# Will this change to a Trainium2 kernel pass its check?

The kernel runs 3 model parts in a row (gemma1b, dsv2, olmo1) on the 8 cores of one Trainium2 chip. It is written with Tile and Bass and kept as a source tree under src/, which a build step joins into one file. The check builds it, runs it in the instruction-level simulator with the race detector on, and compares the outputs with a reference. The source before the change passes.

## The change

~~~diff
--- a/src/common/stream.py
+++ b/src/common/stream.py
@@ -1,8 +1,9 @@
 class Stream:
-    DEPTH = 8
+    DEPTH, PARTS = 8, 2
     def __init__(self, tc):
         self.tc, self.turn = tc, 0
         self.sems = [tc.alloc_semaphore(f"stream{i}") for i in range(self.DEPTH)]
+        self.parts = [tc.alloc_semaphore(f"part{i}") for i in range(self.PARTS)]
         self.left, self.ticks, self.need = tc.alloc_semaphore("left"), 0, 0
     def sent(self, lanes, pause=()):
         with lanes.section("sent", list(pause[:1])) as s:
@@ -26,6 +27,17 @@
             for tensor, source, *dst in loads:
                 queue.dma_start(dst[0] if dst else tensor[:], source).then_inc(sem, 16)
         self.turn += 1
+    def trickle(self, tensor, source, dst):
+        queue, n = self.tc.nc.sync, source.shape[1]
+        with self.tc.tile_critical(name="trickle", done={(self.parts[i], 16 * len(range(i, n, self.PARTS))): [tensor[:]] for i in range(self.PARTS)}):
+            if self.need:
+                queue.wait_ge(self.left, self.need)
+                self.need = 0
+            for k in range(n):
+                part = self.parts[k % self.PARTS]
+                if k >= self.PARTS:
+                    queue.wait_ge(part, 16 * (k // self.PARTS))
+                queue.dma_start(dst[:, k : k + 1, :], source[:, k : k + 1, :]).then_inc(part, 16)
     def run(self, batches):
         for loads in batches:
             self.batch(*loads)
--- a/src/schedule.py
+++ b/src/schedule.py
@@ -103,6 +103,9 @@
     with Round(tc, [g.sumsa0[:], g.sumsa1[:], d.yall0[:], d.yall1[:], d.latall[:]]) as r:
         r.scatter(0, g.parta0[:])
         r.scatter(1, g.parta1[:])
+        stream.sent(env.lanes)
+        stream.gate()
+        stream.trickle(*lifts[0])
         g_ffn.lift_piece(env, g, 0, 4)
         nc.scalar.preload_act_table_set(LOG_EXP)
         g_fold.run(env, g, False, d.y0a)
@@ -112,7 +115,7 @@
         r.gather(4, d.lat[:])
         stream.sent(env.lanes)
         stream.gate()
-        stream.run([load] for load in lifts[:3])
+        stream.run([load] for load in lifts[1:3])
         nc.scalar.preload_act_table_set(GELU)
         g_ffn.lift_piece(env, g, 4, 7, banks=(3, 4, 6))
         d_ffn.prepare(env, d.up1)
@@ -135,6 +138,9 @@
         r.scatter(1, d.part0[:])
         d_mix.products(env, d, 1)
         r.scatter(2, d.part1[:])
+        stream.sent(env.lanes)
+        stream.gate()
+        stream.trickle(*d_layer.lift_loads(env, d)[3])
         g_ffn.lower_piece(env, g, 0, 4)
         d_attn_out.run(env, d, False)
         r.gather(3, d.h2a[:])
@@ -149,10 +155,9 @@
 def dsv2_ffn(env, d, g, o):
     stream = env.stream
     stream.gate()
-    stream.batch(d_layer.lift_loads(env, d)[3])
     stream.run(d_layer.lower_loads(env, d))
     more = o_layer.loads(env, o)
-    stream.batch(more["k"][0])
+    stream.run((more["k"][:1], more["k"][1:2]))
     env.nc.scalar.preload_act_table_set(LOG_EXP)
     g_fold.start(env, g, True)
     d_ffn.pack_more(env, d)
@@ -176,14 +181,15 @@
         d_ffn.lift_piece(env, d, 3, 5)
         nc.scalar.preload_act_table_set(LOG_EXP)
         d_fold.first(env, d)
+        o_cache.run(env, o, 0)
         o_entry.start(env, o, d.y1t)
-        o_cache.run(env, o, 0)
+        o_cache.run(env, o, 1)
         o_entry.finish(env, o)
         r.gather(1, o.h[:])
         r.scatter(5, d.y1t[:, :, 0:6].rearrange("p (s n) t -> p s n t", s=8))
         env.stream.sent(env.lanes, [o.pause])
         env.stream.gate()
-        env.stream.run((more["qkv"][2:], more["k"][1:], more["v"], more["wo"]))
+        env.stream.run((more["qkv"][2:], more["k"][2:], more["v"], more["wo"]))
         o_scores.prepare(env, o)
         nc.scalar.preload_act_table_set(SILU)
         d_ffn.lift_piece(env, d, 5, 6)
@@ -192,7 +198,7 @@
         o_token.run(env, o)
         d_ffn.lower_piece(env, d, 4, 9)
         r.scatter(3, d.partb0[:])
-        for chunk in (1, 2, 3):
+        for chunk in (2, 3):
             o_cache.run(env, o, chunk)
         d_ffn.lower_piece(env, d, 9, 14, o_scores.products(env, o, each=4))
         o_scores.weights(env, o)
~~~

## Review

The diff adds a method trickle to the class Stream with two new semaphores, and calls it twice from src/schedule.py. From the first hunk: how do sent, gate, batch and run in src/common/stream.py wait and count?

~~~text
$ cat -n src/common/stream.py | sed -n '1,60p'
1	class Stream:
2	    DEPTH = 8
3	    def __init__(self, tc):
4	        self.tc, self.turn = tc, 0
5	        self.sems = [tc.alloc_semaphore(f"stream{i}") for i in range(self.DEPTH)]
6	        self.left, self.ticks, self.need = tc.alloc_semaphore("left"), 0, 0
7	    def sent(self, lanes, pause=()):
8	        with lanes.section("sent", list(pause[:1])) as s:
9	            s.pool.up(self.tc.nc.gpsimd.nop())
10	            for t in pause:
11	                self.tc.nc.gpsimd.wait_ge(s.pool.sem, s.pool.n)
12	                s.pool.up(self.tc.nc.gpsimd.memset(t[:], 0.0))
13	            self.tc.nc.gpsimd.nop().then_inc(self.left, 1)
14	        self.ticks += 1
15	    def gate(self):
16	        self.need = self.ticks
17	    def batch(self, *loads, queue=None):
18	        queue = queue or self.tc.nc.sync
19	        sem = self.sems[self.turn % self.DEPTH]
20	        loads = list(loads)
21	        tensors = list({id(load[0]): load[0] for load in loads}.values())
22	        with self.tc.tile_critical(name=f"load{self.turn}", done={(sem, 16 * len(loads)): [t[:] for t in tensors]}):
23	            if self.need:
24	                queue.wait_ge(self.left, self.need)
25	                self.need = 0
26	            for tensor, source, *dst in loads:
27	                queue.dma_start(dst[0] if dst else tensor[:], source).then_inc(sem, 16)
28	        self.turn += 1
29	    def run(self, batches):
30	        for loads in batches:
31	            self.batch(*loads)
32	def pieces(tensor, source, cuts, dst=None):
33	    dst = tensor[:] if dst is None else dst
34	    edges = [0, *cuts, source.shape[1]]
35	    return [(tensor, source[:, a:z, :], dst[:, a:z, :]) for a, z in zip(edges, edges[1:])]
~~~

Lines 19 to 28 showed batch rotating eight semaphores with a done count of 16 per load, restarting at each batch; gate makes the next batch wait on left. Lines 7 to 14 showed sent adding 1 to left on gpsimd. From the hunks of src/schedule.py: which rounds, pieces and stream calls surround the two trickles?

~~~text
$ cat -n src/schedule.py | sed -n '76,155p'
76	        setup.load_rest(nc, env.ins, env.c, t)
77	        g_mix.run(env, g)
78	        r.scatter(1, g.yhead0[:])
79	        r.scatter(2, g.yhead1[:])
80	        stream.sent(env.lanes)
81	        stream.gate()
82	        stream.batch(lifts[2])
83	        g_attn_out.run(env, g)
84	        r.gather(3, g.h20[:])
85	        r.gather(4, g.h21[:])
86	        stream.sent(env.lanes, [g.pause])
87	        r.gather(5, g.h2c[:])
88	        setup.fill_rest(nc, env.lanes, env.arena, env.c, t)
89	def gemma_ffn(env, g, d):
90	    stream = env.stream
91	    stream.gate()
92	    down0, down1 = g_layer.lower_loads(env, g)
93	    more = d_layer.attention_loads(env, d)
94	    stream.run(([more["w_kv"]], down0, down1, [more["w_q"]], [more["w_lift"]], more["w_o"]))
95	    d_ffn.prepare(env, d.gate0, d.gate1, d.up0)
96	    d_keys.prepare(env, d)
97	    keys = d_layer.fold_kv(env, d, lambda i: range(3 * i - 12, 3 * i - 9) if i >= 4 else ())
98	    queries = d_layer.fold_q(env, d, lambda i: (i - 2,) if 2 <= i < 8 else range(6, 9) if i == 8 else ())
99	    g_ffn.first(env, g, keys, queries)
100	def dsv2_attention(env, d, g, o):
101	    nc, tc, stream = env.nc, env.tc, env.stream
102	    lifts = d_layer.lift_loads(env, d)
103	    with Round(tc, [g.sumsa0[:], g.sumsa1[:], d.yall0[:], d.yall1[:], d.latall[:]]) as r:
104	        r.scatter(0, g.parta0[:])
105	        r.scatter(1, g.parta1[:])
106	        g_ffn.lift_piece(env, g, 0, 4)
107	        nc.scalar.preload_act_table_set(LOG_EXP)
108	        g_fold.run(env, g, False, d.y0a)
109	        r.gather(2, d.y0a[:, :FOLDED, :])
110	        r.gather(3, d.y0a[:, FOLDED:, :])
111	        d_latent.run(env, d)
112	        r.gather(4, d.lat[:])
113	        stream.sent(env.lanes)
114	        stream.gate()
115	        stream.run([load] for load in lifts[:3])
116	        nc.scalar.preload_act_table_set(GELU)
117	        g_ffn.lift_piece(env, g, 4, 7, banks=(3, 4, 6))
118	        d_ffn.prepare(env, d.up1)
119	        d_ffn.prepare_lower(env, d)
120	        nc.scalar.preload_act_table_set(LOG_EXP)
121	        d_queries.squares(env, d)
122	        d_queries.products(env, d, 0)
123	        d_queries.products(env, d, 1)
124	        d_queries.turn(env, d)
125	        d_keys.rotary(env, d)
126	        d_keys.run(env, d)
127	    env.nc.gpsimd.tensor_copy(env.c.y0t[:, :, :OWN], d.y0a[:])
128	    d_scores.run(env, d)
129	def dsv2_out(env, d, g, o):
130	    stream = env.stream
131	    with Round(env.tc, [d.sumsx[:], d.sums0[:], d.sums1[:], d.hall2a[:], d.hall2b0[:], d.hall2b1[:], g.sumsb[:]]) as r:
132	        d_mix.start(env, d)
133	        r.scatter(0, d.partx[:])
134	        d_mix.products(env, d, 0)
135	        r.scatter(1, d.part0[:])
136	        d_mix.products(env, d, 1)
137	        r.scatter(2, d.part1[:])
138	        g_ffn.lower_piece(env, g, 0, 4)
139	        d_attn_out.run(env, d, False)
140	        r.gather(3, d.h2a[:])
141	        g_ffn.lower_piece(env, g, 4, 9)
142	        r.scatter(6, g.partb[:])
143	        d_attn_out.run(env, d, True)
144	        r.gather(4, d.h2b0[:])
145	        r.gather(5, d.h2b1[:])
146	        stream.sent(env.lanes, [g.pause, g.pause])
147	        env.nc.scalar.preload_act_table_set(SILU)
148	        d_ffn.gates(env, d)
149	def dsv2_ffn(env, d, g, o):
150	    stream = env.stream
151	    stream.gate()
152	    stream.batch(d_layer.lift_loads(env, d)[3])
153	    stream.run(d_layer.lower_loads(env, d))
154	    more = o_layer.loads(env, o)
155	    stream.batch(more["k"][0])
~~~

From the done argument at src/common/stream.py line 22: where does the library define tile_critical and the handling of done?

~~~text
$ grep -rnE 'def tile_critical|done\b.*sem|sem_clear|critical.*done|done.*critical' lib/concourse
(library or docs, not printed)
~~~

Lines 103 to 147 of src/schedule.py showed the first trickle after scatter 1 and before g_ffn.lift_piece, the second before lower_piece, inside open Rounds. The grep pointed to lib/concourse/tile_rust.pyi lines 673 and 849. What does tile_critical promise on clearing and on reuse of a semaphore?

~~~text
$ cat -n lib/concourse/tile_rust.pyi | sed -n '845,924p'
(library or docs, not printed)
~~~

From lift_loads and the k loads in src/schedule.py lines 102 and 155: which tiles do they fill, and where do the plans place those tiles?

~~~text
$ grep -rnE 'def lift_loads|lift_loads|w_lift|up0|up1|gate0|gate1|\bk0\b|"k"|more\[' src
src/olmo1/layer.py:8:        "k": [(t, k[:, CHUNK // 2 * i : CHUNK // 2 * (i + 1), :], wide(t)) for i, t in enumerate((m.k0, m.k1, m.k2, m.k3))],
src/olmo1/cache.py:6:    keys = (m.k0, m.k1, m.k2, m.k3)[chunk]
src/olmo1/scores.py:7:    keys = (m.k0, m.k1, m.k2, m.k3)
src/main.py:10:        "dsv2_w_q": columns, "dsv2_w_lift": columns, "dsv2_w_o": rows,
src/gemma1b/layer.py:8:def lift_loads(env, m):
src/gemma1b/layer.py:10:    return (m.gate, rows(env, "w_gate")), (m.up0, up[:, :LATE, :]), (m.up1, up[:, LATE:, :])
src/gemma1b/plan.py:9:    "up0": (W + 37632, [128, 4, 864], BF16),
src/gemma1b/plan.py:10:    "up1": (W + 44544, [128, 5, 864], BF16),
src/gemma1b/ffn.py:11:        lambda i, k: m.up0[:, k, AT[i] : AT[i] + ROWS[i]] if k < LATE else m.up1[:, k - LATE, AT[i] : AT[i] + ROWS[i]],
src/gemma1b/ffn.py:24:    uses = [m.hall0, m.hall1, m.gate, m.up0, m.up1, m.down0, m.down1, m.act, m.hida, m.parta0, m.parta1, *b[:7]]
src/gemma1b/ffn.py:30:        s.release(m.hall0, m.hall1, m.gate, m.up0, m.up1, m.act, *b[:3])
src/gemma1b/ffn.py:35:    with lanes.section("gemma.lift", [m.hallc, m.gate, m.up0, m.up1, m.act, m.hidb, *b[: min(3, last - first)]]) as s:
src/schedule.py:69:        lifts = g_layer.lift_loads(env, g)
src/schedule.py:94:    stream.run(([more["w_kv"]], down0, down1, [more["w_q"]], [more["w_lift"]], more["w_o"]))
src/schedule.py:95:    d_ffn.prepare(env, d.gate0, d.gate1, d.up0)
src/schedule.py:102:    lifts = d_layer.lift_loads(env, d)
src/schedule.py:118:        d_ffn.prepare(env, d.up1)
src/schedule.py:152:    stream.batch(d_layer.lift_loads(env, d)[3])
src/schedule.py:155:    stream.batch(more["k"][0])
src/schedule.py:173:        env.stream.run((more["qkv"][:1], more["qkv"][1:2]))
src/schedule.py:186:        env.stream.run((more["qkv"][2:], more["k"][1:], more["v"], more["wo"]))
src/dsv2/layer.py:7:    loads = {name: (w, rows(env, name)) for w, name in ((m.wkv, "w_kv"), (m.wq, "w_q"), (m.lift, "w_lift"))}
src/dsv2/layer.py:38:def lift_loads(env, m):
src/dsv2/layer.py:40:    for name, tensors in (("w_gate", (m.gate0, m.gate1)), ("w_up", (m.up0, m.up1))):
src/dsv2/plan.py:8:    "gate0": (W + 116480, [128, 5568], BF16),
src/dsv2/plan.py:9:    "gate1": (W + 127616, [128, 5568], BF16),
src/dsv2/plan.py:10:    "up0": (W, [128, 5568], BF16),
src/dsv2/plan.py:11:    "up1": (W + 11136, [128, 5568], BF16),
src/dsv2/ffn.py:14:        *(lambda i, k, w=w: w[k // 8][:, 684 * (k % 8) + 128 * i : 684 * (k % 8) + 128 * i + 128] for w in ((m.gate0, m.gate1), (m.up0, m.up1))),
src/dsv2/ffn.py:34:    with env.lanes.section("dsv2.gates", [m.ha, m.gate0, m.gate1, m.lit, m.hida, bank]) as s:
src/dsv2/ffn.py:36:        nc.scalar.wait_ge(s.pe.sem, s.pe.up(_products(nc, bank, m, (m.gate0, m.gate1))))
src/dsv2/ffn.py:42:        nc.vector.wait_ge(s.pe.sem, s.pe.up(_products(nc, bank, m, (m.up0, m.up1))))
src/dsv2/ffn.py:60:    with env.lanes.section("dsv2.lift", [m.hb0, m.hb1, m.gate0, m.gate1, m.up0, m.up1, m.act, m.hidb, *banks, *middle[0]]) as s:
~~~

Lines 849 to 855 of tile_rust.pyi gave a signature and no rule on clearing, so that stays open. The src grep showed gate0 at W + 116480 and up1 at W + 11136 in src/dsv2/plan.py. Which other tiles there share the bytes of gate0 and up1?

~~~text
$ cat -n src/dsv2/plan.py | sed -n '1,75p'
1	from src.common.arena import BF16, CONST, F32, WEIGHT as W, WORK as A
2	TABLE = {
3	    "wkv": (W + 69312, [128, 16, 576], BF16),
4	    "wq": (W + 87744, [128, 16, 384], BF16),
5	    "wqr": (W + 100032, [128, 9, 128], BF16),
6	    "lift": (W + 104128, [128, 4, 512], BF16),
7	    "wo": (W + 108224, [128, 2, 2048], BF16),
8	    "gate0": (W + 116480, [128, 5568], BF16),
9	    "gate1": (W + 127616, [128, 5568], BF16),
10	    "up0": (W, [128, 5568], BF16),
11	    "up1": (W + 11136, [128, 5568], BF16),
12	    "down0": (W + 22272, [128, 6, 1024], BF16),
13	    "down1": (W + 34560, [128, 6, 1024], BF16),
14	    "wkr": (A + 25152, [128, 9, 128], BF16),
15	    "wtmp": (A + 39712, [128, 2, 576], F32),
16	    "y0a": (CONST + 5536, [128, 9, 32], BF16),
17	    "yall0": (W + 138752, [128, 8, 5, 32], BF16),
18	    "yall1": (W + 141312, [128, 8, 4, 32], BF16),
19	    "sqall": (W + 143360, [128, 9, 256], BF16),
20	    "rsq": (A + 53952, [128, 2], F32),
21	    "xga": (A + 13280, [128, 16, 6], F32),
22	    "xgb": (A + 13664, [128, 16, 26], F32),
23	    "sq": (A + 15328, [128, 9, 32], BF16),
24	    "sqa": (A + 15328, [128, 16, 6], BF16),
25	    "sqb": (A + 15520, [128, 16, 26], BF16),
26	    "lv": (A + 13280, [128, 4, 256], BF16),
27	    "rs": (A + 17376, [128, 32], F32),
28	    "lat": (A + 17504, [128, 5, 32], BF16),
29	    "latg": (A + 17824, [128, 4, 32], F32),
30	    "lsq": (A + 18336, [128, 4, 32], BF16),
31	    "lrs": (A + 18592, [128, 32], F32),
32	    "mixa": (A + 18720, [128, 2, 48], BF16),
33	    "mixb": (A + 18912, [128, 2, 208], BF16),
34	    "latall": (A + 29920, [128, 8, 5, 32], BF16),
35	    "q": (A + 32480, [128, 3, 256], BF16),
36	    "kn": (A + 34016, [128, 2, 256], BF16),
37	    "kr": (A + 16352, [128, 2, 256], BF16),
38	    "v": (A + 36064, [128, 2, 256], BF16),
39	    "t": (A + 47008, [128, 2, 256], F32),
40	    "kt": (A + 20736, [128, 2, 256], F32),
41	    "sm": (W + 146944, [128, 4, 256], F32),
42	    "st": (A + 53888, [128, 16], F32),
43	    "p": (W + 138752, [128, 4, 256], BF16),
44	    "inv": (W + 140800, [128, 2, 256], F32),
45	    "pt": (W + 144896, [128, 2, 2, 256], BF16),
46	    "partx": (A + 37088, [128, 8, 16, 6], BF16),
47	    "part0": (A + 38624, [128, 8, 8, 26], BF16),
48	    "part1": (A + 41952, [128, 8, 8, 26], BF16),
49	    "sumsx": (A + 22848, [128, 8, 16, 6], BF16),
50	    "sums0": (A + 24384, [128, 8, 8, 26], BF16),
51	    "sums1": (A + 27712, [128, 8, 8, 26], BF16),
52	    "x1": (A + 32480, [128, 16, 32], F32),
53	    "h2a": (A + 16352, [128, 16, 6], BF16),
54	    "h2b0": (A + 16544, [128, 8, 26], BF16),
55	    "h2b1": (A + 16960, [128, 8, 26], BF16),
56	    "hall2a": (A + 3328, [128, 8, 16, 6], BF16),
57	    "hall2b0": (A + 4864, [128, 8, 8, 26], BF16),
58	    "hall2b1": (A + 8192, [128, 8, 8, 26], BF16),
59	    "ha": (A + 17504, [128, 16, 48], BF16),
60	    "hb0": (A + 37088, [128, 8, 208], BF16),
61	    "hb1": (A + 40416, [128, 8, 208], BF16),
62	    "act": (A + 34560, [128, 3, 208], F32),
63	    "lit": (A + 20736, [128, 288], F32),
64	    "hida": (A + 19744, [128, 6, 48], BF16),
65	    "hidb": (A, [128, 6, 208], BF16),
66	    "parta": (A + 23232, [128, 8, 16, 6], BF16),
67	    "sumsa": (A + 24768, [128, 8, 16, 6], BF16),
68	    "partb0": (A + 37920, [128, 8, 8, 26], BF16),
69	    "partb1": (A + 41248, [128, 8, 8, 26], BF16),
70	    "sumsb0": (A + 44576, [128, 8, 8, 26], BF16),
71	    "sumsb1": (A + 47904, [128, 8, 8, 26], BF16),
72	    "y1t": (A + 51232, [128, 16, 32], BF16),
73	    "nat0": (A + 23232, [128, 1024], BF16),
74	    "nat1": (A + 20736, [128, 1024], BF16),
75	}
~~~

From src/gemma1b/plan.py lines 9 and 10 in the grep: which gemma tiles cover W + 116480 to W + 127616, where gate0 now arrives before lift_piece 0 to 4, and W + 11136 to W + 22272, where up1 arrives?

~~~text
$ cat -n src/gemma1b/plan.py | sed -n '1,70p'
1	from src.common.arena import BF16, CONST, F32, WEIGHT as W, WORK as A
2	TABLE = {
3	    "wk0": (W, [128, 4, 256], BF16),
4	    "wk1": (W + 2048, [128, 5, 256], BF16),
5	    "wv": (W + 4608, [128, 9, 256], BF16),
6	    "wq": (W + 9216, [128, 9, 256], BF16),
7	    "wo": (W + 13824, [128, 2, 1152], BF16),
8	    "gate": (W + 22080, [128, 9, 864], BF16),
9	    "up0": (W + 37632, [128, 4, 864], BF16),
10	    "up1": (W + 44544, [128, 5, 864], BF16),
11	    "down0": (W + 53184, [128, 7, 640], BF16),
12	    "down1": (W + 62144, [128, 7, 512], BF16),
13	    "xo": (A, [128, 1152], BF16),
14	    "xt": (A + 2304, [128, 9, 48], F32),
15	    "sq": (A + 4032, [128, 9, 48], BF16),
16	    "xg": (A + 4896, [128, 9, 48], F32),
17	    "rs": (A + 49600, [128, 48], F32),
18	    "kprod": (A + 6624, [128, 4, 48], F32),
19	    "ksq": (A + 7392, [128, 2, 48], BF16),
20	    "krs": (A + 7584, [128, 48], F32),
21	    "kvo": (A + 7776, [128, 4, 48], BF16),
22	    "kvall": (A + 8160, [128, 8, 4, 48], BF16),
23	    "xgo": (A + 11232, [128, 9, 48], BF16),
24	    "xq": (W + 69312, [128, 2, 1152], BF16),
25	    "sqq": (W + 73920, [128, 9, 192], BF16),
26	    "xgq": (A + 20544, [128, 9, 192], BF16),
27	    "vt": (A + 47008, [128, 2, 384], BF16),
28	    "v": (A + 43168, [128, 3, 256], BF16),
29	    "qprod": (A + 15168, [128, 4, 192], F32),
30	    "qsq": (A + 18240, [128, 2, 192], BF16),
31	    "rq": (A + 19008, [128, 2], F32),
32	    "rs2": (A + 19072, [128, 48], F32),
33	    "pause": (W + 79744, [128, 1024], BF16),
34	    "qt": (A + 19776, [128, 2, 192], BF16),
35	    "sm": (A + 20544, [128, 2, 384], F32),
36	    "p": (A + 23616, [128, 2, 384], BF16),
37	    "inv": (A + 25152, [128, 192], F32),
38	    "qraw": (A + 25920, [128, 2, 192], F32),
39	    "kraw": (A + 27456, [128, 2, 48], F32),
40	    "pt": (A + 28224, [128, 3, 192], BF16),
41	    "st": (A + 29376, [128, 16], F32),
42	    "mix": (A + 29440, [128, 2, 192], BF16),
43	    "yhead0": (A + 15168, [128, 8, 5, 24], BF16),
44	    "yhead1": (A + 17088, [128, 8, 4, 24], BF16),
45	    "ysums0": (A + 49792, [128, 8, 5, 24], BF16),
46	    "ysums1": (A + 51712, [128, 8, 4, 24], BF16),
47	    "t": (A + 30208, [128, 9, 48], F32),
48	    "h20": (A + 31936, [128, 5, 32], BF16),
49	    "h21": (A + 32256, [128, 4, 32], BF16),
50	    "h2c": (A + 32512, [128, 9, 16], BF16),
51	    "x1": (A + 45280, [128, 9, 32], F32),
52	    "x1b": (CONST + 1920, [128, 9, 16], F32),
53	    "hall0": (A + 32800, [128, 8, 5, 32], BF16),
54	    "hall1": (A + 35360, [128, 8, 4, 32], BF16),
55	    "hallc": (A + 37408, [128, 8, 9, 16], BF16),
56	    "act": (A, [128, 3, 256], F32),
57	    "hida": (A + 3072, [128, 7, 256], BF16),
58	    "hidb": (A + 52096, [128, 7, 128], BF16),
59	    "parta0": (A + 6912, [128, 8, 5, 32], BF16),
60	    "parta1": (A + 9472, [128, 8, 4, 32], BF16),
61	    "partb": (A, [128, 8, 9, 16], BF16),
62	    "sumsa0": (A + 20544, [128, 8, 5, 32], BF16),
63	    "sumsa1": (A + 23104, [128, 8, 4, 32], BF16),
64	    "sumsb": (A + 49792, [128, 8, 9, 16], BF16),
65	    "fold": (A + 11520, [128, 9, 32], F32),
66	    "fsq": (A + 12672, [128, 9, 32], BF16),
67	    "nat": (A + 20736, [128, 1152], BF16),
68	}
~~~

From k[1:2], now loaded in dsv2_ffn by the diff at line 155: where does src/olmo1/plan.py place its tiles, and which file builds sections and releases tiles?

~~~text
$ grep -rnE '\(W \+|\(W,|^W =|def section|def release|def open|def tile|def place|\.place\(|\.release\(|\.enter\(|tile_critical|alloc_semaphore' src
src/olmo1/output.py:20:def place(every):
src/olmo1/plan.py:3:    **{f"k{i}": (W + 71424 + 6144 * i, [128, 24, 128], BF16) for i in range(4)},
src/olmo1/plan.py:4:    "v": (W + 46848, [128, 96, 128], BF16),
src/olmo1/plan.py:5:    "wq": (W + 96000, [128, 16, 256], BF16),
src/olmo1/plan.py:6:    "wk": (W + 104192, [128, 16, 256], BF16),
src/olmo1/plan.py:7:    "wv": (W + 138752, [128, 16, 256], BF16),
src/olmo1/plan.py:8:    "wo0": (W + 112384, [128, 8, 256], BF16),
src/olmo1/plan.py:9:    "wo1": (W + 146944, [128, 8, 256], BF16),
src/olmo1/plan.py:10:    "pause": (W + 112384, [128, 1024], BF16),
src/main.py:15:def tile_stack_gemma1b_dsv2_olmo1_kernel(tc, ins, outs):
src/gemma1b/output.py:11:def place(every):
src/gemma1b/plan.py:3:    "wk0": (W, [128, 4, 256], BF16),
src/gemma1b/plan.py:4:    "wk1": (W + 2048, [128, 5, 256], BF16),
src/gemma1b/plan.py:5:    "wv": (W + 4608, [128, 9, 256], BF16),
src/gemma1b/plan.py:6:    "wq": (W + 9216, [128, 9, 256], BF16),
src/gemma1b/plan.py:7:    "wo": (W + 13824, [128, 2, 1152], BF16),
src/gemma1b/plan.py:8:    "gate": (W + 22080, [128, 9, 864], BF16),
src/gemma1b/plan.py:9:    "up0": (W + 37632, [128, 4, 864], BF16),
src/gemma1b/plan.py:10:    "up1": (W + 44544, [128, 5, 864], BF16),
src/gemma1b/plan.py:11:    "down0": (W + 53184, [128, 7, 640], BF16),
src/gemma1b/plan.py:12:    "down1": (W + 62144, [128, 7, 512], BF16),
src/gemma1b/plan.py:24:    "xq": (W + 69312, [128, 2, 1152], BF16),
src/gemma1b/plan.py:25:    "sqq": (W + 73920, [128, 9, 192], BF16),
src/gemma1b/plan.py:33:    "pause": (W + 79744, [128, 1024], BF16),
src/gemma1b/ffn.py:30:        s.release(m.hall0, m.hall1, m.gate, m.up0, m.up1, m.act, *b[:3])
src/schedule.py:42:    t = setup.place(nc, env.arena)
src/schedule.py:175:        r.to_rank0(6, g.nat[:48, :], g_output.place(y0))
src/schedule.py:207:        r.to_rank0(7, d.nat0[:32, :], g_output.place(y1[0]))
src/schedule.py:211:        r.to_rank0(8, d.nat1[:32, :], g_output.place(y1[1]))
src/schedule.py:213:        r.to_rank0(9, o.y[:48, :], o_output.place(o.rows))
src/common/stream.py:5:        self.sems = [tc.alloc_semaphore(f"stream{i}") for i in range(self.DEPTH)]
src/common/stream.py:6:        self.left, self.ticks, self.need = tc.alloc_semaphore("left"), 0, 0
src/common/stream.py:22:        with self.tc.tile_critical(name=f"load{self.turn}", done={(sem, 16 * len(loads)): [t[:] for t in tensors]}):
src/common/order.py:64:        self.ctx = self.tc.tile_critical(name=self.name, done=self.done)
src/common/order.py:71:    def release(self, *tensors):
src/common/order.py:108:        self.sets = [{e: tc.alloc_semaphore(f"lane_{e}{i}") for e in ENGINES} for i in range(self.RING)]
src/common/order.py:109:    def section(self, name, uses):
src/common/setup.py:23:def place(nc, arena):
src/dsv2/plan.py:3:    "wkv": (W + 69312, [128, 16, 576], BF16),
src/dsv2/plan.py:4:    "wq": (W + 87744, [128, 16, 384], BF16),
(57 lines in all)
~~~

The plans showed gate0 from W + 116480 clear of the gemma rows, up1 ending at W + 22272 and so overlapping gate from W + 22080 by 192 bytes, and k1 (W + 77568 to W + 83712) over g.pause (W + 79744). From src/common/order.py line 64: which semaphores does a section take for done?

~~~text
$ cat -n src/common/order.py | sed -n '40,119p'
40	        self.known, self.marks = {}, [{}]
41	    def learn(self, sem, count):
42	        for line in self.section.lines.values():
43	            if line.sem is sem:
44	                seen = {**(line.marks[count] if count <= line.n else {}), line: count}
45	                self.known |= {other: max(n, self.known.get(other, 0)) for other, n in seen.items()}
46	    def touch(self, ins, operands):
47	        self.order[ins.ins.name] = at = len(self.order)
48	        self.open += [(at, x.tensor.name) for x in operands if hasattr(x, "tensor")]
49	    def up(self, ins):
50	        ins.then_inc(self.sem, 1)
51	        self.n += 1
52	        at = self.order.get(ins.ins.name, -1)
53	        self.last |= {name: self.n for i, name in self.open if i <= at}
54	        self.open = [(i, name) for i, name in self.open if i > at]
55	        self.marks.append({**self.known, self: self.n})
56	        return self.n
57	class Section:
58	    def __init__(self, tc, engines, name, sems, uses):
59	        self.tc, self.engines, self.name, self.uses, self.done = tc, engines, name, list(uses), {}
60	        self.lines = {e: Line(self, sems[e]) for e in ENGINES}
61	        self.early = set()
62	    def __enter__(self):
63	        self.pe, self.act, self.dve, self.pool = self.lines.values()
64	        self.ctx = self.tc.tile_critical(name=self.name, done=self.done)
65	        self.ctx.__enter__()
66	        self.engines.section = self
67	        return self
68	    def free(self, line, count, *tensors):
69	        self.done.setdefault((line.sem, count), []).extend(t[:] for t in tensors)
70	        self.early |= {id(t) for t in tensors}
71	    def release(self, *tensors):
72	        for line in self.lines.values():
73	            if line.n:
74	                self.free(line, line.n, *tensors)
75	    def warm(self):
76	        self.pool.up(self.tc.nc.gpsimd.nop())
77	    def tick(self, line):
78	        engine = getattr(self.engines, next(ENGINES[e] for e in ENGINES if self.lines[e] is line))
79	        engine.wait_ge(line.sem, line.n)
80	        line.up(engine.nop())
81	    def _users(self, name):
82	        users = [(line, line.last[name]) for line in self.lines.values() if name in line.last]
83	        users = users or [(line, line.n) for line in self.lines.values() if line.n]
84	        for line, n in users:
85	            if all(line.marks[n].get(other, 0) >= m for other, m in users):
86	                return [(line, n)]
87	        return users
88	    def __exit__(self, *exc):
89	        self.engines.section = None
90	        if exc[0] is None:
91	            for name in ENGINES.values():
92	                getattr(self.engines, name).flush()
93	            named = set(self.done)
94	            for t in self.uses:
95	                for line, n in self._users(t[:].tensor.name) if id(t) not in self.early else ():
96	                    while (line.sem, n) in named and n < line.n:
97	                        n += 1
98	                    self.done.setdefault((line.sem, n), []).append(t[:])
99	            for line in self.lines.values():
100	                assert not line.open, (self.name, line.open)
101	                if line.n:
102	                    self.done.setdefault((line.sem, line.n), [])
103	        return self.ctx.__exit__(*exc)
104	class Lanes:
105	    RING = 4
106	    def __init__(self, tc, engines):
107	        self.tc, self.engines, self.turn = tc, engines, 0
108	        self.sets = [{e: tc.alloc_semaphore(f"lane_{e}{i}") for e in ENGINES} for i in range(self.RING)]
109	    def section(self, name, uses):
110	        sems = self.sets[self.turn % self.RING]
111	        self.turn += 1
112	        return Section(self.tc, self.engines, name, sems, uses)
~~~

Lines 57 to 112 of order.py showed sections rotating four semaphore sets. The earlier library grep pointed to tile_rust.pyi line 673. Does the text there say how done semaphores are cleared and reused?

~~~text
$ cat -n lib/concourse/tile_rust.pyi | sed -n '628,700p'
(library or docs, not printed)
~~~

Lines 671 to 697 of tile_rust.pyi did not say how done semaphores are cleared, so reuse of part0 and part1 stays open. From the hunk that moves o_cache.run(env, o, 1) ahead of o_entry.finish: which tiles and banks does src/olmo1/cache.py use, and what does chunk 1 overwrite?

~~~text
$ cat -n src/olmo1/cache.py | sed -n '1,50p'
1	from src.common.arena import half
2	from src.olmo1.config import CHUNK, HALF
3	BANKS = ((0, 1, 2), (3, 4, 0), (1, 2, 3), (4, 0, 1))
4	def run(env, m, chunk):
5	    nc, c, b = env.nc, env.c, [env.banks[i] for i in BANKS[chunk]]
6	    keys = (m.k0, m.k1, m.k2, m.k3)[chunk]
7	    with env.lanes.section("olmo.cache", [keys, c.ident, *b]) as s:
8	        pe, act, dve = s.pe, s.act, s.dve
9	        freed = []
10	        for g, at in enumerate(range(0, CHUNK, 8)):
11	            bank = half(b[g % len(b)])
12	            if g >= len(b):
13	                line, count = freed[g - len(b)]
14	                nc.tensor.wait_ge(line.sem, count)
15	            for i in range(8):
16	                end = nc.tensor.transpose(bank[:, 128 * i : 128 * i + 128], keys[:, at + i, :], c.ident[:, :])
17	            full = pe.up(end)
18	            order = lambda ap, names: ap.rearrange(f"p ({names} s) -> p b j h s", b=4, j=2, h=2, s=HALF)
19	            dst, got = order(keys[:, at : at + 8, :].rearrange("p n e -> p (n e)"), "b h j"), order(bank[:, :], "b j h")
20	            if (g + chunk) % 2:
21	                nc.vector.wait_ge(pe.sem, full)
22	                freed.append((dve, dve.up(nc.vector.tensor_copy(dst, got))))
23	            else:
24	                nc.scalar.wait_ge(pe.sem, full)
25	                freed.append((act, act.up(nc.scalar.copy(dst, got))))
~~~

Lines 3 to 25 of cache.py showed chunk 1 rewriting k1 in place through banks 3, 4 and 0, held by its section. Since k1 covers g.pause and lies inside wkv, and trickle indexes dst and source by rows: where is each pause written, who reads wkv, and what shapes does lift_loads pass?

~~~text
$ grep -rnE 'pause|m\.wkv|tensors|sent\(|def rows|reshape|alloc_tile|\.wait_ge\(self\.left|def __getattr__|"w_gate"|sync\.(wait|dma)|queue=' src
src/olmo1/output.py:23:    env.nc.sync.dma_start(out.rearrange("(j c) d -> c j d", c=8)[:, :, 0:256], m.y[:SEQS, :])
src/olmo1/output.py:25:    env.nc.sync.dma_start(out.rearrange("(j c) d -> c j d", c=8)[:, :, 256:], m.rows[:SEQS, :])
src/olmo1/plan.py:10:    "pause": (W + 112384, [128, 1024], BF16),
src/gemma1b/output.py:5:def rows(env, m):
src/gemma1b/output.py:18:        piece = env.nc.sync.dma_start(out[at : at + 96, :], every[at : at + 96, :])
src/gemma1b/layer.py:2:def rows(env, name):
src/gemma1b/layer.py:10:    return (m.gate, rows(env, "w_gate")), (m.up0, up[:, :LATE, :]), (m.up1, up[:, LATE:, :])
src/gemma1b/plan.py:33:    "pause": (W + 79744, [128, 1024], BF16),
src/schedule.py:57:        stream.batch(*loads, queue=nc.scalar)
src/schedule.py:67:        stream.sent(env.lanes)
src/schedule.py:80:        stream.sent(env.lanes)
src/schedule.py:86:        stream.sent(env.lanes, [g.pause])
src/schedule.py:113:        stream.sent(env.lanes)
src/schedule.py:146:        stream.sent(env.lanes, [g.pause, g.pause])
src/schedule.py:170:        env.stream.sent(env.lanes)
src/schedule.py:184:        env.stream.sent(env.lanes, [o.pause])
src/common/stream.py:7:    def sent(self, lanes, pause=()):
src/common/stream.py:8:        with lanes.section("sent", list(pause[:1])) as s:
src/common/stream.py:10:            for t in pause:
src/common/stream.py:17:    def batch(self, *loads, queue=None):
src/common/stream.py:21:        tensors = list({id(load[0]): load[0] for load in loads}.values())
src/common/stream.py:22:        with self.tc.tile_critical(name=f"load{self.turn}", done={(sem, 16 * len(loads)): [t[:] for t in tensors]}):
src/common/stream.py:24:                queue.wait_ge(self.left, self.need)
src/common/order.py:15:    def __getattr__(self, name):
src/common/order.py:34:    def __getattr__(self, name):
src/common/order.py:68:    def free(self, line, count, *tensors):
src/common/order.py:69:        self.done.setdefault((line.sem, count), []).extend(t[:] for t in tensors)
src/common/order.py:70:        self.early |= {id(t) for t in tensors}
src/common/order.py:71:    def release(self, *tensors):
src/common/order.py:74:                self.free(line, line.n, *tensors)
src/common/setup.py:49:    nc.sync.dma_start(t.turns[:], t.tables[:, :])
src/common/setup.py:50:    nc.sync.dma_start(c.pos[:, 0:2], t.where[:, 0:2])
src/common/setup.py:54:            nc.sync.dma_start(t.grow2[at : at + rows, :], ins[name].rearrange("(r d) -> r d", d=128))
src/common/setup.py:57:        nc.sync.dma_start(t.grow2[row : row + 1, :].rearrange("p (r d) -> p r d", r=2), twice)
src/common/setup.py:59:        nc.sync.dma_start(t.cs2[:, i, :, :], ins["dsv2_" + name].rearrange("(q p) d -> p q d", p=128))
src/common/leave.py:2:def rows(nc, s, banks, ident, src, tokens, tiles, out, first=(), each=8):
src/dsv2/latent.py:7:    uses = [m.y0a, m.sq, m.rs, m.wkv, m.wkr, m.lat, m.latg, m.lsq, m.lrs, c.ones, c.gain, c.eps, b[5], b[6], b[7]]
src/dsv2/latent.py:14:                w = m.wkv[:, k, 128 * n : 128 * n + 128] if n < L else m.wkr[:, k, :]
src/dsv2/output.py:5:def rows(env, m, half, every, place):
src/dsv2/output.py:13:    env.nc.sync.dma_start(out[:, HALF * half : HALF * half + HALF], every[half][:, :])
(48 lines in all)
~~~

The grep showed pause tiles named by sent at lines 86, 146 and 184 of src/schedule.py, with g.pause at 86 and 146 only, and m.wkv read at src/dsv2/latent.py line 14. It was cut at 40 of 48 lines and did not show the shapes in lift_loads. Which result does the check give on the changed kernel?

## Verdict

1. The change loads gate0 and up1 earlier in row DMAs, loads k1 in dsv2_ffn, and runs cache chunk 0 before o_entry.start and chunk 1 between it and o_entry.finish.
2. Bytes of gate0: W + 116480 to W + 127616. The gemma plan and the dsv2 plan place no other tile there, so no live gemma tile is hit.
3. Bytes of up1: W + 11136 to W + 22272, over the first 192 bytes of gemma gate at W + 22080. The last g_ffn.lift_piece shown is at line 117 of src/schedule.py, ahead of dsv2_out, so the tile order likely holds.
4. k1 covers g.pause (W + 79744) and lies inside wkv. The sent of line 146 precedes the new load, and latent.py reads wkv in dsv2_attention. Lines 156 to 215 were not all read.
5. Counts: a part admits a DMA only after its previous one has finished, so one is in flight per part. The second trickle lists the same two sems again, as stream sems and the lane sets of order.py are listed again with counts from zero. How the library treats such reuse was not read: open, and the heaviest risk.
6. Queues: left is raised by a gpsimd nop ahead of each trickle, and after gate the trickle waits for left on the sync queue before its first DMA. Queues of the Rounds were not read: open.
7. cache.py rewrites k1 in place under its section, with banks 3, 4 and 0 named.
8. Source shapes for trickle were not read: open. The balance favours a pass.

Forecast: passes.

## The check

~~~text
tile_stack_gemma1b_dsv2_olmo1.py: 48 modules, 2004 lines
Relative error of output 0 in the simulator: 5.159e-03
Relative error of output 1 in the simulator: 6.776e-03
Relative error of output 2 in the simulator: 7.658e-03
1 passed
~~~

## What the pass rests on

The check passed with relative errors up to 7.658e-03. Open before it: reuse of the parts, Round queues and source shapes. From src/dsv2/layer.py line 38 in the grep of lift_loads: how many rows do source and dst hold, and so which final counts do the two parts reach?

~~~text
$ cat -n src/dsv2/layer.py | sed -n '1,60p'
1	from src.common.consts import ACT, ALU, gain
2	from src.common.stream import pieces
3	from src.dsv2.config import GEMMA_TILES as G, TILES
4	def rows(env, name):
5	    return env.ins["dsv2_" + name].rearrange("(k p) n -> p k n", p=128)
6	def attention_loads(env, m):
7	    loads = {name: (w, rows(env, name)) for w, name in ((m.wkv, "w_kv"), (m.wq, "w_q"), (m.lift, "w_lift"))}
8	    loads["w_o"] = pieces(m.wo, rows(env, "w_o"), (1,))
9	    return loads
10	def _fold(nc, s, m, c, w, k, freed, parts):
11	    g = lambda k: gain(c, "dsv2_g_a")[:, k : k + 1]
12	    if k + G < TILES:
13	        term = m.wtmp[:, k % 2, : w.shape[2]]
14	        if k - 2 in freed:
15	            nc.scalar.wait_ge(s.dve.sem, freed[k - 2])
16	        nc.vector.wait_ge(s.act.sem, s.act.up(nc.scalar.activation(term, w[:, k + G, :], ACT.Copy, scale=g(k + G))))
17	    for to, columns in parts:
18	        if k + G < TILES:
19	            ins = nc.vector.scalar_tensor_tensor(to, columns(w[:, k, :]), g(k), columns(term), ALU.mult, ALU.add)
20	        else:
21	            ins = nc.vector.tensor_scalar(to, columns(w[:, k, :]), g(k), None, ALU.mult)
22	        freed[k] = s.dve.up(ins)
23	def fold_kv(env, m, tiles):
24	    freed = {}
25	    def work(s, i):
26	        for k in tiles(i):
27	            rotary = m.wkr[:, k, :].rearrange("p (r e) -> p r e", r=2), lambda ap: ap[:, 512:576].unsqueeze(1).to_broadcast([128, 2, 64])
28	            _fold(env.nc, s, m, env.c, m.wkv, k, freed, [(m.wkv[:, k, :512], lambda ap: ap[:, :512]), rotary])
29	    return (m.wkv, m.wkr, m.wtmp, env.c.gain), work
30	def fold_q(env, m, tiles):
31	    freed = {}
32	    heads = lambda ap: ap.rearrange("p (h e) -> p h e", h=2)
33	    def work(s, i):
34	        for k in tiles(i):
35	            rotary = heads(m.wqr[:, k, :]), lambda ap: heads(ap)[:, :, 128:192]
36	            _fold(env.nc, s, m, env.c, m.wq, k, freed, [(heads(m.wq[:, k, :])[:, :, :128], lambda ap: heads(ap)[:, :, :128]), rotary])
37	    return (m.wq, m.wqr, m.wtmp, env.c.gain), work
38	def lift_loads(env, m):
39	    out = []
40	    for name, tensors in (("w_gate", (m.gate0, m.gate1)), ("w_up", (m.up0, m.up1))):
41	        for i, t in enumerate(tensors):
42	            out.append((t, rows(env, name)[:, 8 * i : 8 * i + 8, :], t[:, : 8 * 684].rearrange("p (k n) -> p k n", k=8)))
43	    return out
44	def lower_loads(env, m):
45	    out = []
46	    for i, t in enumerate((m.down0, m.down1)):
47	        down = env.ins["dsv2_w_down"][:, 1024 * i : 1024 * i + 1024]
48	        out.append([(t, down[:640, :].rearrange("(k p) n -> p k n", p=128), t[:, :5, :]), (t, down[640:, :], t[:44, 5, :])])
49	    return out
~~~

From the readers of gate0 and up1 that the grep named in src/dsv2/ffn.py lines 14, 34 to 42 and 60: what does prepare do to these tiles, and which slices do the readers take?

~~~text
$ cat -n src/dsv2/ffn.py | sed -n '1,60p'
1	from src.common import ffn
2	from src.common.consts import ACT, ALU
3	from src.dsv2.config import FIRST, HIDDEN_ROWS, OWN, SPLIT, TILES
4	TILES_ROWS = list(enumerate(HIDDEN_ROWS))
5	def prepare(env, *tensors):
6	    for t in tensors:
7	        env.nc.gpsimd.memset(t[:, 8 * 684 :], 0.0)
8	def prepare_lower(env, m):
9	    for t in (m.down0, m.down1):
10	        env.nc.gpsimd.memset(t[:, 5, :], 0.0)
11	def _lift(nc, s, m, banks, tiles, hid, moving, columns, split, middle=None):
12	    return ffn.lift(
13	        nc, s, banks, tiles, TILES,
14	        *(lambda i, k, w=w: w[k // 8][:, 684 * (k % 8) + 128 * i : 684 * (k % 8) + 128 * i + 128] for w in ((m.gate0, m.gate1), (m.up0, m.up1))),
15	        moving,
16	        ACT.Silu, lambda i: m.act[:, i, :], lambda i: hid[: HIDDEN_ROWS[i], i, :], columns, split, middle=middle,
17	    )
18	def _lower(nc, s, m, banks, outs, hid, out, ready, columns, beside=None, halves=None, sent=()):
19	    ffn.lower(
20	        nc, s, banks, outs, 6,
21	        lambda n, k: (m.down0, m.down1)[n // SPLIT][:, k, 128 * (n % SPLIT) : 128 * (n % SPLIT) + 128],
22	        lambda k: hid[:, k, :], ready,
23	        out, columns, lambda bank: bank.rearrange("p (c t) -> p c t", c=8), halves, beside=beside, sent=sent,
24	    )
25	N = 8 * FIRST
26	def _products(nc, bank, m, w):
27	    for i in range(len(HIDDEN_ROWS)):
28	        for k in range(TILES):
29	            stationary = w[k // 8][:, 684 * (k % 8) + 128 * i : 684 * (k % 8) + 128 * i + 128]
30	            last = nc.tensor.matmul(bank[:, N * i : N * i + N], stationary, m.ha[:, k, :], start=k == 0, stop=k == TILES - 1)
31	    return last
32	def gates(env, m):
33	    nc, bank = env.nc, env.banks[6]
34	    with env.lanes.section("dsv2.gates", [m.ha, m.gate0, m.gate1, m.lit, m.hida, bank]) as s:
35	        s.dve.up(nc.vector.memset(m.hida[:, 5, :], 0.0))
36	        nc.scalar.wait_ge(s.pe.sem, s.pe.up(_products(nc, bank, m, (m.gate0, m.gate1))))
37	        nc.scalar.activation(m.lit[:, : 5 * N], bank[:, : 5 * N], ACT.Silu)
38	        s.act.up(nc.scalar.activation(m.lit[: HIDDEN_ROWS[-1], 5 * N :], bank[: HIDDEN_ROWS[-1], 5 * N : 6 * N], ACT.Silu))
39	def ups(env, m):
40	    nc, bank = env.nc, env.banks[7]
41	    def work(s):
42	        nc.vector.wait_ge(s.pe.sem, s.pe.up(_products(nc, bank, m, (m.up0, m.up1))))
43	        for rows, tiles in ((128, slice(0, 5)), (HIDDEN_ROWS[-1], slice(5, 6))):
44	            columns = slice(N * tiles.start, N * tiles.stop)
45	            out = m.hida[:rows, tiles, :].rearrange("p i t -> p (i t)")
46	            s.dve.up(nc.vector.tensor_tensor(out, m.lit[:rows, columns], bank[:rows, columns], ALU.mult))
47	    return (m.ha, m.lit, m.hida, bank), work
48	def lower(env, m):
49	    nc, b = env.nc, env.banks
50	    with env.lanes.section("dsv2.lower", [m.hida, m.down0, m.down1, m.parta, *b[:4]]) as s:
51	        _lower(nc, s, m, b[:4], range(TILES), m.hida, lambda n: m.parta[:, :, n, :], (), 8 * FIRST, sent=m.parta)
52	def pack(nc, s, m):
53	    return s.dve.up(nc.vector.tensor_copy(m.ha[:].rearrange("p n (c t) -> p c n t", c=8), m.hall2a[:]))
54	def pack_more(env, m):
55	    for hall, out in ((m.hall2b0, m.hb0), (m.hall2b1, m.hb1)):
56	        with env.lanes.section("dsv2.pack_more", [hall, out]) as s:
57	            s.dve.up(env.nc.vector.tensor_copy(out[:].rearrange("p n (c t) -> p c n t", c=8), hall[:]))
58	def lift_piece(env, m, first, last, split=0, middle=((), None)):
59	    nc, banks = env.nc, env.banks[:6] if split else env.banks[5 : 5 + min(3, last - first)]
60	    with env.lanes.section("dsv2.lift", [m.hb0, m.hb1, m.gate0, m.gate1, m.up0, m.up1, m.act, m.hidb, *banks, *middle[0]]) as s:
~~~

Lines 40 to 43 of src/dsv2/layer.py showed eight rows per load, so each part reaches 16 times 4, or 64. Prepare writes from column 8 * 684 on, outside the trickled columns. The reuse of the parts and the Round queues stay open. Does the check fail when the count of the second part no longer guards the tile?

The done argument of trickle ties the tile to both parts at 64, because rows 0, 2, 4 and 6 count on one and rows 1, 3, 5 and 7 on the other. With the tile named at the first part alone, its reader waits for the even rows. Row 7 is issued last, after a wait that covers rows 1, 3 and 5, and no wait on part 0 covers row 7. The matmuls of _products on gate0 or up1 should then read row 7 without an order against its DMA, and the race detector should report it. The empty list keeps the final count declared.

~~~diff
--- a/src/common/stream.py
+++ b/src/common/stream.py
@@ -29,7 +29,7 @@
         self.turn += 1
     def trickle(self, tensor, source, dst):
         queue, n = self.tc.nc.sync, source.shape[1]
-        with self.tc.tile_critical(name="trickle", done={(self.parts[i], 16 * len(range(i, n, self.PARTS))): [tensor[:]] for i in range(self.PARTS)}):
+        with self.tc.tile_critical(name="trickle", done={(self.parts[i], 16 * len(range(i, n, self.PARTS))): [] if i else [tensor[:]] for i in range(self.PARTS)}):
             if self.need:
                 queue.wait_ge(self.left, self.need)
                 self.need = 0
~~~

Data race: the build likely accepts the patch, and the race detector reports a RaceCondition between the DMA of row 7 into gate0 or up1 on the sync queue and a matmul that reads that tile.

~~~text
tile_stack_gemma1b_dsv2_olmo1.py: 48 modules, 2004 lines
E   concourse.bass_interp.WorkerRaceCondition: Worker process crashed during simulation: 3 (exit code 1), 6 (exit code 1), 8 (exit code 1)
E   Worker 3 raised bass_rust.RaceCondition: Single-core race (core 2)
E   READ(timed_kernel/dsv2_gate0_181) without proper synchronization with prior op WRITE(timed_kernel/dsv2_gate0_181) that updates part1 to 64, but this READ only waited on part1 >= 48. The prior op is SDMA packets on HWDGE queue of SP (qSPDynamicHW) engines 0,1,2,3,4,5,6,7,8,9,10,11,12,13,14,15 (#39 on engine 0).
E   Prior Instruction I-1243 :  SP DMACopy wait:S[part1]>=48 out=[dt.bfloat16@timed_kernel/dsv2_gate0_181_set+4788:[[5568, 128], [1, 684]]] in=[dt.bfloat16@dsv2_w_gate_set+612864:[[684, 128], [1, 684]]] queue=qSPDynamicHW mode=Copy oob_is_err=True cce_op=AluOpType.bypass single_packet=False ant_dge_precooked=True  update:S[part1]+=16 layer=timed_kernel
E   Current Instruction I-2126 :  PE Matmult out=[dt.float32@bank6_set:[[512, 128], [1, 48]]] in=[dt.bfloat16@timed_kernel/dsv2_ha_232_set+336:[[768, 128], [1, 48]], dt.bfloat16@timed_kernel/dsv2_gate0_181_set+4788:[[5568, 128], [1, 128]]] start_tensor_calc=False stop_tensor_calc=False tile_size=(128, 128) tile_position=(0, 0)  layer=timed_kernel
E   Prior WRITE AP: PhysicalAccessPattern(ap=[[5568, 128], [1, 684]], offset=4788, dtype=dt.bfloat16, dynamic_ap_info=None, memref='timed_kernel/dsv2_gate0_181', memsetref='timed_kernel/dsv2_gate0_181_set', shape_register=None, bass_ap=None)
E   Current READ AP: PhysicalAccessPattern(ap=[[5568, 128], [1, 128]], offset=4788, dtype=dt.bfloat16, dynamic_ap_info=None, memref='timed_kernel/dsv2_gate0_181', memsetref='timed_kernel/dsv2_gate0_181_set', shape_register=None, bass_ap=None)
E   Shadow view of prior WRITE:976
E   Shadow view of current READ:1522
E   Prior Instruction Traceback:
E     File "test_sim_stack_gemma1b_dsv2_olmo1.py", line 1161, in test_tile_stack_gemma1b_dsv2_olmo1
E       _rtest()
E     File "test_sim_stack_gemma1b_dsv2_olmo1.py", line 867, in test_tile_stack_gemma1b_dsv2_olmo1
E       _ret = tile_stack_gemma1b_dsv2_olmo1_kernel(tc, ins, outs)
E     File "src/main.py:17, in tile_stack_gemma1b_dsv2_olmo1_kernel
E       schedule__run(tc, {name: ap for name, ap in ins.items()}, outs, stack)
E     File "src/schedule.py:46, in schedule__run
E       schedule__dsv2_attention(env, d, g, o)
E     File "src/schedule.py:108, in schedule__dsv2_attention
E       stream.trickle(*lifts[0])
E     File "src/common/stream.py:40, in trickle
E       queue.dma_start(dst[:, k : k + 1, :], source[:, k : k + 1, :]).then_inc(part, 16)
E   Current Instruction Traceback:
E     File "test_sim_stack_gemma1b_dsv2_olmo1.py", line 1161, in test_tile_stack_gemma1b_dsv2_olmo1
E       _rtest()
E     File "test_sim_stack_gemma1b_dsv2_olmo1.py", line 867, in test_tile_stack_gemma1b_dsv2_olmo1
E       _ret = tile_stack_gemma1b_dsv2_olmo1_kernel(tc, ins, outs)
E     File "src/main.py:17, in tile_stack_gemma1b_dsv2_olmo1_kernel
E       schedule__run(tc, {name: ap for name, ap in ins.items()}, outs, stack)
E     File "src/schedule.py:47, in schedule__run
E       schedule__dsv2_out(env, d, g, o)
E     File "src/schedule.py:154, in schedule__dsv2_out
E       dsv2_ffn__gates(env, d)
E     File "src/dsv2/ffn.py:36, in dsv2_ffn__gates
E       nc.scalar.wait_ge(s.pe.sem, s.pe.up(dsv2_ffn___products(nc, bank, m, (m.gate0, m.gate1))))
E     File "src/dsv2/ffn.py:30, in dsv2_ffn___products
E       last = nc.tensor.matmul(bank[:, dsv2_ffn__N * i : dsv2_ffn__N * i + dsv2_ffn__N], stationary, m.ha[:, k, :], start=k == 0, stop=k == dsv2_config__TILES - 1)
E     File "src/common/order.py:23, in call
E       ins = op(*args, **kwargs)
E   caused by RuntimeError: in instruction I-2126: OpDebugInfo(OpDebugInfoData { op_name: None, tensorizer_id: None, filename: Some("tile_stack_gemma1b_dsv2_olmo1.py"), lineno: Some(87), bass_funcname: Some("common_order__Engine.__getattr__.<locals>.call"), kernel_name: Some("test_tile_stack_gemma1b_dsv2_olmo1:timed_kernel"), 
E   (The other workers' errors are in this exception's `raised`, and on stderr.)
1 failed
~~~

## Why

In src/common/stream.py, trickle sends eight rows through the sync queue, the even ones counted on part0 and the odd ones on part1, and its done argument names the tile at 64 on both. The changed kernel passed with that. With the tile named at part0 alone, the run failed with a RaceCondition: a matmul of _products read row 7 of gate0, whose DMA brings part1 to 64, while the read had waited only for part1 >= 48. The runs do not isolate the reuse of part0 and part1 by the second trickle, the earlier loads of up1 and k1, or the earlier cache chunk. To carry away: a load passed where its done argument named the tile at the full count of each semaphore its DMAs raised, and raced where the tile was left off one of two.

Read before the verdict: src/common/stream.py:1-60, src/schedule.py:76-155, lib/concourse/tile_rust.pyi:845-924, src/dsv2/plan.py:1-75, src/gemma1b/plan.py:1-70, src/common/order.py:40-119, lib/concourse/tile_rust.pyi:628-700, src/olmo1/cache.py:1-50.
